# Will this change to a Trainium2 kernel pass its check?

The kernel runs 3 model parts in a row (switch, bloom560, glmedge) on the 8 cores of one Trainium2 chip. It is written with Tile and Bass and kept as a source tree under src/, which a build step joins into one file. The check builds it, runs it in the instruction-level simulator with the race detector on, and compares the outputs with a reference. The source before the change passes.

## The change

~~~diff
--- a/src/bloom560/plan.py
+++ b/src/bloom560/plan.py
@@ -13,7 +13,7 @@
     ),
     **stack(A0 + 22_016, ("zall2_0", [8, 6, 64], BF), ("zall2_1", [8, 6, 64], BF), ("mix2", [8, 128], BF), ("got2", [8, 128], BF)),
     **stack(A0 + 22_016, ("hid2", [32, 128], BF), ("h3t", [8, 128], BF), ("z3", [1024], BF)),
-    **stack(A0 + 38_944, ("y1b_0", [512], BF), ("y1b_1", [512], BF), ("brow2", [2, 1024], BF), end=A0 + 45_088),
+    **stack(A0 + 38_944, ("y1b", [1024], BF), ("brow2", [2, 1024], BF), end=A0 + 45_088),
     **stack(
         A0 + 47_136,
         ("slope2", [2], BF), ("ga2", [6], BF), ("ba2", [6], BF), ("gx2", [6], BF), ("bx2", [6], BF), ("ga2f", [6], F32), ("gx2f", [6], F32),
--- a/src/bloom560/sections.py
+++ b/src/bloom560/sections.py
@@ -36,9 +36,9 @@
     nc = k.nc
     with section(
         k, "bloom_mlp",
-        pe="ps zeros ones brow2 ident y0b got2 wo2 z3 h3t hid2 y1b_0 y1b_1 odd3h " + " ".join(f"wd2_{i}" for i in range(8)),
+        pe="ps zeros ones brow2 ident y0b got2 wo2 z3 h3t hid2 y1b odd3h " + " ".join(f"wd2_{i}" for i in range(8)),
         act="ps mv2 shift2 z3 h3t gm2f bm2f hid2 cols r3",
-        dve="st2 mv2 shift2 z3 h3t gm2f bm2f y1b_1 junk3 r3 odd3 odd3r odd3h strip3 own3 g3 g3f w3u",
+        dve="st2 mv2 shift2 z3 h3t gm2f bm2f junk3 r3 odd3 odd3r odd3h strip3 own3 g3 g3f w3u",
     ):
         late = load.load_down(k, (6, 7))
         gain = glm_load.load_gain(k)
--- a/src/glmedge/front.py
+++ b/src/glmedge/front.py
@@ -16,16 +16,16 @@
     nc, a, pe, v, s, dve, act = k.nc, k.a, k.pe, k.nc.vector, k.nc.scalar, k.dve, k.act
     (lo, mid), (_, hi) = HALVES
     pe.wait(v, done[0])
-    one = dve(v.tensor_copy(a.y1b_0[:], a.ps[:, lo:mid]))
-    finished(k, dve, "y1b_0")
+    one = dve(v.tensor_copy(a.y1b[:, lo:mid], a.ps[:, lo:mid]))
+    finished(k, dve, "y1b")
     dve.wait(v, one)
-    dve(mean_square(nc, v, a.junk3[:], a.y1b_0[:], R, a.r3[:, 0:1]))
+    dve(mean_square(nc, v, a.junk3[:], a.y1b[:, lo:mid], R, a.r3[:, 0:1]))
     pe.wait(s, done[1])
-    two = act(s.copy(a.y1b_1[:], a.ps[:, mid:hi]))
-    finished(k, act, "y1b_1")
+    two = act(s.copy(a.y1b[:, mid:hi], a.ps[:, mid:hi]))
+    finished(k, act, "y1b")
     act.wait(v, two)
     dve.wait(v, dve.n)
-    dve.wait(v, dve(mean_square(nc, v, a.junk3[:], a.y1b_1[:], R, a.r3[:, 1:2])))
+    dve.wait(v, dve(mean_square(nc, v, a.junk3[:], a.y1b[:, mid:hi], R, a.r3[:, 1:2])))
     dve.wait(s, dve(v.tensor_scalar(a.r3[:, 0:1], a.r3[:, 0:1], a.r3[:, 1:2], EPS, op0=ALU.add, op1=ALU.add)))
     act.wait(s, act(s.activation(a.r3[:, 0:1], a.r3[:, 0:1], ACTF.Ln)))
     return one, two, act(s.activation(a.r3[:, 0:1], a.r3[:, 0:1], ACTF.Exp, scale=-0.5))
@@ -38,9 +38,8 @@
     k.act.wait(nc.tensor, two)
     out = a.bank(2)
     for t in range(KT):
-        for rows, half in ((slice(0, 64), a.y1b_0), (slice(64, 128), a.y1b_1)):
-            for term in range(2):
-                last = nc.tensor.matmul(out[rows, 16 * t : 16 * t + 16], half[0:32, t::KT], a.odd3h[0:32, term, :], start=term == 0, stop=term == 1)
+        for term in range(2):
+            last = nc.tensor.matmul(out[:, 16 * t : 16 * t + 16], a.y1b[0:32, t::KT], a.odd3h[0:32, term, :], start=term == 0, stop=term == 1)
     pe.wait(v, pe(last))
     dve(v.tensor_copy(a.x4own[:], out[:, 0:128].rearrange("p (k j) -> p k j", k=KT)))
 
--- a/src/glmedge/mlp.py
+++ b/src/glmedge/mlp.py
@@ -38,7 +38,7 @@
 def down(k, hid):
     nc, a, pe = k.nc, k.a, k.pe
     for n in range(4):
-        last = nc.tensor.matmul(a.bank(BANKS[n]), a.own3[0:32, :], (a.y1b_0, a.y1b_1)[n % 2][0:32, :], start=True, stop=False)
+        last = nc.tensor.matmul(a.bank(BANKS[n]), a.own3[0:32, :], a.y1b[0:32, 512 * (n % 2) : 512 * (n % 2) + 512], start=True, stop=False)
     for n in range(4):
         for m in range(FT):
             k.dve.wait(nc.tensor, hid[m // 4])
@@ -51,6 +51,8 @@
     out = a.bank(3)[:, 0:256]
     for r in range(8):
         last = nc.tensor.matmul(out, a.ident[:], a.parts3[:, r, :], start=r == 0, stop=r == 7)
-    pe.wait(nc.scalar, pe(last))
+    added = pe(last)
+    pe.wait(nc.scalar, added)
     k.act(nc.scalar.copy(a.y2b[:], out))
+    return added
 
--- a/src/glmedge/plan.py
+++ b/src/glmedge/plan.py
@@ -3,7 +3,7 @@
     **stack(WO2, ("w3g", [2, 8, 768], BF), ("w3u", [2, 8, 768], BF), end=A0 + 22_016),
     **stack(WU2, ("wd3", [6, 2048], BF)),
     **stack(A0 + 22_016, ("part3", [8, 256], BF), ("parts3", [8, 256], BF)),
-    **stack(WU2 + 24_576, ("y2all", [8, 256], BF), ("y1all_0", [8, 512], BF), ("y1all_1", [8, 512], BF)),
+    **stack(WU2 + 24_576, ("y2all", [8, 256], BF), ("y1all", [8, 1024], BF)),
     **stack(A0 + 30_208, ("hid3", [6, 128], BF), ("gate3", [768], F32), ("y2b", [256], BF), ("junk3", [512], BF), ("x4own", [8, 16], BF), end=A0 + 38_400),
     **stack(A0 + 45_088, ("x4", [8, 8, 16], BF)),
     **stack(
--- a/src/glmedge/sections.py
+++ b/src/glmedge/sections.py
@@ -4,7 +4,7 @@
 def feed(k):
     with section(
         k, "glm_mlp",
-        pe="ps w3g w3u x4 own3 y1b_0 y1b_1 hid3 wd3 zeros",
+        pe="ps w3g w3u x4 own3 y1b hid3 wd3 zeros",
         act="ps gate3 part3",
         dve="ps gate3 hid3 part3",
     ):
@@ -14,5 +14,5 @@
 def finish(k):
     with section(k, "glm_sum", pe="ps ident parts3 zeros", act="ps y2b"):
         warm(k, 0, 12)
-        mlp.add_up(k)
+        k.pe.wait(k.nc.sync, mlp.add_up(k))
 
--- a/src/schedule.py
+++ b/src/schedule.py
@@ -20,12 +20,12 @@
         exchange(k, [(a.got2[:], a.mix2[:])], rearrange=HEADS)
         store_y0 = rows_to_rank0(k, a.y0b, None, k.outs[0])
         bloom.feed(k)
-        store_y1 = rows_to_rank0(k, a.y1b_0, a.y1all_0, k.outs[1][:, 0:512])
-        on_rank0(k, lambda: (store_y0(), store_y1()))
+        on_rank0(k, store_y0)
         exchange(k, [(a.x4[:], a.x4own[:])], repeat="R p k m -> S p R k m")
-        on_rank0(k, rows_to_rank0(k, a.y1b_1, a.y1all_1, k.outs[1][:, 512:1024]))
+        store_y1 = rows_to_rank0(k, a.y1b, a.y1all, k.outs[1])
         glm.feed(k)
         exchange(k, [(a.parts3[:], a.part3[:])], rearrange="R p S f -> S p R f")
         glm.finish(k)
+        on_rank0(k, store_y1)
         columns_to_rank0(k, a.y2b, a.y2all, k.outs[2])
 
~~~

## Review

The change merges y1b_0 and y1b_1 into y1b and y1all_0 and y1all_1 into y1all, and moves the rank 0 store. Which lines of src name these tiles or call rows_to_rank0, on_rank0 and finished?

~~~text
$ grep -rnE 'y1b|y1all|rows_to_rank0|on_rank0|finished|columns_to_rank0' src
src/bloom560/sections.py:3:from src.common.order import finished, section
src/bloom560/sections.py:18:        finished(k, k.dve, "z2t", "ps")
src/bloom560/sections.py:39:        pe="ps zeros ones brow2 ident y0b got2 wo2 z3 h3t hid2 y1b_0 y1b_1 odd3h " + " ".join(f"wd2_{i}" for i in range(8)),
src/bloom560/sections.py:41:        dve="st2 mv2 shift2 z3 h3t gm2f bm2f y1b_1 junk3 r3 odd3 odd3r odd3h strip3 own3 g3 g3f w3u",
src/bloom560/sections.py:52:        finished(k, k.pe, *(f"wu2_{i}" for i in range(8)))
src/bloom560/sections.py:60:        finished(k, k.dve, "x4own", "ps", "w3g")
src/bloom560/plan.py:16:    **stack(A0 + 38_944, ("y1b_0", [512], BF), ("y1b_1", [512], BF), ("brow2", [2, 1024], BF), end=A0 + 45_088),
src/switch/sections.py:5:from src.common.order import finished, section
src/switch/sections.py:79:        finished(k, k.act, "sent")
src/switch/sections.py:80:        finished(k, k.dve, "sent")
src/switch/sections.py:103:        finished(k, k.act, "back")
src/switch/sections.py:104:        finished(k, k.dve, "back")
src/schedule.py:2:from src.common.exchange import columns_to_rank0, exchange, on_rank0, rows_to_rank0
src/schedule.py:21:        store_y0 = rows_to_rank0(k, a.y0b, None, k.outs[0])
src/schedule.py:23:        store_y1 = rows_to_rank0(k, a.y1b_0, a.y1all_0, k.outs[1][:, 0:512])
src/schedule.py:24:        on_rank0(k, lambda: (store_y0(), store_y1()))
src/schedule.py:26:        on_rank0(k, rows_to_rank0(k, a.y1b_1, a.y1all_1, k.outs[1][:, 512:1024]))
src/schedule.py:30:        columns_to_rank0(k, a.y2b, a.y2all, k.outs[2])
src/common/order.py:16:def finished(k, counter, *names):
src/common/exchange.py:11:def on_rank0(k, work):
src/common/exchange.py:28:def rows_to_rank0(k, tile, every, out):
src/common/exchange.py:40:def columns_to_rank0(k, tile, every, out):
src/common/exchange.py:46:    on_rank0(k, store)
src/glmedge/sections.py:7:        pe="ps w3g w3u x4 own3 y1b_0 y1b_1 hid3 wd3 zeros",
src/glmedge/mlp.py:41:        last = nc.tensor.matmul(a.bank(BANKS[n]), a.own3[0:32, :], (a.y1b_0, a.y1b_1)[n % 2][0:32, :], start=True, stop=False)
src/glmedge/front.py:3:from src.common.order import finished
src/glmedge/front.py:19:    one = dve(v.tensor_copy(a.y1b_0[:], a.ps[:, lo:mid]))
src/glmedge/front.py:20:    finished(k, dve, "y1b_0")
src/glmedge/front.py:22:    dve(mean_square(nc, v, a.junk3[:], a.y1b_0[:], R, a.r3[:, 0:1]))
src/glmedge/front.py:24:    two = act(s.copy(a.y1b_1[:], a.ps[:, mid:hi]))
src/glmedge/front.py:25:    finished(k, act, "y1b_1")
src/glmedge/front.py:28:    dve.wait(v, dve(mean_square(nc, v, a.junk3[:], a.y1b_1[:], R, a.r3[:, 1:2])))
src/glmedge/front.py:41:        for rows, half in ((slice(0, 64), a.y1b_0), (slice(64, 128), a.y1b_1)):
src/glmedge/plan.py:6:    **stack(WU2 + 24_576, ("y2all", [8, 256], BF), ("y1all_0", [8, 512], BF), ("y1all_1", [8, 512], BF)),
~~~

The grep listed the users: front.py, mlp.py, three sections.py files, both plan.py files, schedule.py, exchange.py and order.py. How do rows_to_rank0, on_rank0 and exchange in exchange.py issue transfers and waits?

~~~text
$ cat -n src/common/exchange.py | sed -n '1,60p'
1	from concourse import mybir
2	from concourse.replica_groups import get_cc_xor_peer_info
3	from src.common.arena import BF
4	from src.common.kernel import CORES
5	def exchange(k, parts, **pattern):
6	    with k.tc.collective(replica_groups=CORES, shared_outs=[out for out, _ in parts], sems=len(parts) + 1) as cc:
7	        for (out, in_), sem in zip(parts, cc.sems):
8	            inc = cc.remote_dma_broadcast_einops(out, in_, remote_sem=sem, local_sem=cc.sems[-1], **pattern)
9	            cc.wait_inc(sem, inc, acquire=[out])
10	            cc.wait_inc(cc.sems[-1], k.nc.gpsimd.remote_dma_broadcast_local_sem_inc, acquire_for_writing=[in_], block_collective=True)
11	def on_rank0(k, work):
12	    for arm in k.tc.SwitchCoreId([mybir.EngineType.SP], n=128):
13	        if arm.logical % 8 == 0:
14	            work()
15	def to_rank0(k, tile, every, place):
16	    tc = k.tc
17	    with tc.collective(replica_groups=CORES, shared_outs=[every], sems=1, stream=tile.display_name) as cc:
18	        for arm in tc.SwitchCoreId([mybir.EngineType.Pool], n=128):
19	            rank = arm.logical % 8
20	            if rank:
21	                peer = get_cc_xor_peer_info(arm.logical, rank, node_id_4=arm.node_id_4)
22	                route = dict(pid=peer.peer_pid, routing_id=peer.peer_routing_id, dma_engine_mask=peer.peer_dma_mask)
23	                cc.remote_dma(place(rank), tile[:], remote_sem=cc.sems[0], **route)
24	                continue
25	            cc.wait_entry_barrier(synchronizes=[])
26	            masks = [get_cc_xor_peer_info(arm.logical ^ r, r, node_id_4=arm.node_id_4).peer_dma_mask for r in range(1, 8)]
27	            cc.wait_inc(cc.sems[0], sum(mask.bit_count() for mask in masks), acquire=[every])
28	def rows_to_rank0(k, tile, every, out):
29	    sync, n = k.nc.sync, tile.shape[1]
30	    through_hbm = every is None
31	    every = k.nc.dram_tensor(f"{tile.display_name}_all", [8, 128, n], BF) if through_hbm else every
32	    rows = out[:, :].rearrange("(b r j) f -> b j r f", b=4, r=8)
33	    sync.dma_start(out=rows[:, :, 0, :], in_=tile[:])
34	    def store():
35	        for b in range(4):
36	            part = every[1:, 32 * b : 32 * b + 32, :].rearrange("r j f -> j r f") if through_hbm else every[32 * b : 32 * b + 32, 1:, :]
37	            sync.dma_start(out=rows[b, :, 1:, :], in_=part)
38	    to_rank0(k, tile, every[:, :, :], (lambda rank: every[rank, :, :]) if through_hbm else (lambda rank: every[:, rank, :]))
39	    return store
40	def columns_to_rank0(k, tile, every, out):
41	    n = tile.shape[1]
42	    def store():
43	        k.nc.sync.dma_start(out=out[:, 0:n], in_=tile[:])
44	        k.nc.sync.dma_start(out=out[:, n:], in_=every[:, 1:, :].rearrange("p r f -> p (r f)"))
45	    to_rank0(k, tile, every[:], lambda rank: every[:, rank, :])
46	    on_rank0(k, store)
~~~

The same grep named order.py line 16 for finished, which the change now calls twice with the name y1b. How do finished and section record and release tiles?

~~~text
$ cat -n src/common/order.py | sed -n '1,80p'
1	from contextlib import contextmanager
2	class Counter:
3	    def __init__(self, tc, name, engine):
4	        self.sem, self.engine, self.n = tc.alloc_semaphore(name), engine, 0
5	        self.seen = {}
6	    def __call__(self, ins, by=1):
7	        ins.then_inc(self.sem, by)
8	        self.n += by
9	        return self.n
10	    def wait(self, engine, tick):
11	        if tick > self.seen.get(engine, 0):
12	            engine.wait_ge(self.sem, tick)
13	            self.seen[engine] = tick
14	    def reset(self):
15	        self.n, self.seen = 0, {}
16	def finished(k, counter, *names):
17	    k.early.setdefault((counter.sem, counter.n), []).extend(getattr(k.a, x)[:] for x in names)
18	@contextmanager
19	def section(k, name, **uses):
20	    counters = dict(pe=k.pe, act=k.act, dve=k.dve, pool=k.pool)
21	    for c in counters.values():
22	        c.reset()
23	    k.stream.reset()
24	    k.early, done = {}, {}
25	    with k.tc.tile_critical(name=name, done=done):
26	        yield
27	        for which, names in uses.items():
28	            c = counters[which]
29	            assert c.n, (name, which)
30	            done.setdefault((c.sem, c.n), []).extend(getattr(k.a, x)[:] for x in names.split())
31	        for key, tensors in (*k.early.items(), *k.stream.done.items()):
32	            done.setdefault(key, []).extend(tensors)
~~~

The same grep named schedule.py lines 21 to 30 for the stores that the change moves. What is the complete order of sections, exchanges and stores in that file?

~~~text
$ cat -n src/schedule.py | sed -n '1,40p'
1	from src.bloom560 import sections as bloom
2	from src.common.exchange import columns_to_rank0, exchange, on_rank0, rows_to_rank0
3	from src.glmedge import sections as glm
4	from src.switch import sections as switch
5	from src.switch.fallback import fallback
6	HEADS, ROWS = "R p S t -> S p R t", "R (S j) a f -> S (R j) a f"
7	def run(k):
8	    a = k.a
9	    with k.tc.manual_schedule():
10	        switch.attend(k)
11	        exchange(k, [(a.got1[:], a.mix1[:])], rearrange=HEADS)
12	        switch.dispatch(k)
13	        exchange(k, [(a.sent_in[:], a.sent[:])], rearrange=ROWS, sizes=dict(j=16))
14	        switch.expert(k)
15	        exchange(k, [(a.back_in[:], a.back[:])], rearrange=ROWS, sizes=dict(j=16))
16	        fallback(k)
17	        bloom.begin(k)
18	        exchange(k, [(out[:], a.z2t[:, c, :, :]) for c, out in enumerate((a.zall2_0, a.zall2_1))], repeat="R p k t -> S p R k t")
19	        bloom.attend(k)
20	        exchange(k, [(a.got2[:], a.mix2[:])], rearrange=HEADS)
21	        store_y0 = rows_to_rank0(k, a.y0b, None, k.outs[0])
22	        bloom.feed(k)
23	        store_y1 = rows_to_rank0(k, a.y1b_0, a.y1all_0, k.outs[1][:, 0:512])
24	        on_rank0(k, lambda: (store_y0(), store_y1()))
25	        exchange(k, [(a.x4[:], a.x4own[:])], repeat="R p k m -> S p R k m")
26	        on_rank0(k, rows_to_rank0(k, a.y1b_1, a.y1all_1, k.outs[1][:, 512:1024]))
27	        glm.feed(k)
28	        exchange(k, [(a.parts3[:], a.part3[:])], rearrange="R p S f -> S p R f")
29	        glm.finish(k)
30	        columns_to_rank0(k, a.y2b, a.y2all, k.outs[2])
~~~

Section passes its done map of semaphore counts to tile_critical (order.py 25 to 32), and exchange.py 17 to 27 put the arrivals in a collective with a stream. Where does lib define tile_critical, collective, SwitchCoreId and manual_schedule?

~~~text
$ grep -rnE 'def (tile_critical|collective|SwitchCoreId|manual_schedule|remote_dma|wait_inc|wait_entry_barrier|alloc_semaphore)|class .*Critical' lib/concourse
(library or docs, not printed)
~~~

Schedule.py 21 to 30 showed y1's rank 0 stores on SP ahead of glm.feed, and the diff puts the rank 0 store behind glm.finish. Which lines of src use the SP queue, nc.sync, or the Pool queue?

~~~text
$ grep -rnE 'sync|gpsimd|stream' src
src/bloom560/sections.py:47:        k.pe.wait(nc.sync, ticks[1])
src/bloom560/sections.py:53:        k.pe.wait(nc.sync, k.pe.n)
src/bloom560/attention.py:141:        k.pe.wait(k.nc.sync, k.pe.n)
src/bloom560/prepare.py:6:    a, g = k.a, k.nc.gpsimd
src/bloom560/prepare.py:19:    a, g, v, s, pool, dve, act = k.a, k.nc.gpsimd, k.nc.vector, k.nc.scalar, k.pool, k.dve, k.act
src/bloom560/load.py:4:    st, a, ins = k.stream, k.a, k.ins
src/bloom560/load.py:5:    k.pool.wait(k.nc.sync, zeros)
src/bloom560/load.py:15:    st, a, ins = k.stream, k.a, k.ins
src/bloom560/load.py:24:        k.stream.load(k.a.wo2, k.a.wo2[:, i : i + 4, :], w[:, i : i + 4, :])
src/bloom560/load.py:29:        k.stream.load(tile, tile[:], w[:, c, :])
src/bloom560/load.py:33:    return {c: k.stream.load(tile, tile[:], w[c, :, :, :]) for c, tile in tiles.items()}
src/bloom560/load.py:36:        k.stream.load(k.a.brow2, k.a.brow2[0:1, i, :], k.ins[f"bloom560_{name}"][:].unsqueeze(0))
src/switch/fallback.py:21:        nc.sync.dma_start(out=a.fw[:, 0, :, :], in_=gate[:, :, cols])
src/switch/fallback.py:22:        nc.sync.dma_start(out=a.fw[:, 1, :, :], in_=up[:, :, cols])
src/switch/fallback.py:23:        nc.sync.dma_start(out=a.fd[:], in_=down[:, m, :])
src/switch/sections.py:19:        ones = k.pool(nc.gpsimd.memset(a.v1[:, :, :, 64:65], 1.0))
src/switch/sections.py:21:            zeros = k.pool(nc.gpsimd.memset(tile[:], 0.0))
src/switch/sections.py:91:        tail = k.pool(nc.gpsimd.memset(a.hid1[:, :, experts.SLOTS :], 0.0))
src/switch/sections.py:94:        k.pe.wait(nc.sync, k.pe.n)
src/switch/sections.py:98:        k.pe.wait(nc.sync, k.pe.n)
src/switch/route.py:6:    g, st, a = k.ins["switch_gates"], k.stream, k.a
src/switch/front.py:9:        ticket = k.stream.load(k.a.x1all, k.a.x1all[:, 4 * half + i : 4 * half + i + 2, :], x[:, i : i + 2, :])
src/switch/front.py:31:    nc, a, s, g, act, pool = k.nc, k.a, k.nc.scalar, k.nc.gpsimd, k.act, k.pool
src/switch/load.py:5:    st, a, pb = k.stream, k.a, k.ins["switch_pos_bias"]
src/switch/load.py:14:            k.stream.load(wo1, wo1[rows, h::2, :], w[head, :, :, :])
src/switch/load.py:16:    k.stream.load(k.a.xo, k.a.xo[:], src(k.ins["switch_x"], k.pid_s * (32 * D), (256 * D, 4), (D, 32), (1, D)))
src/switch/load.py:23:            k.stream.load(tile, tile[:, n * i : n * i + n, :], w[:, n * i : n * i + n, :])
src/switch/qkv.py:11:    return {m: k.stream.load(a.w_raw, a.w_raw[:, m, :, :], ins[f"switch_w_{'qkv'[m]}"][:, :].rearrange("(p k) c -> p k c", p=128)) for m in names}
src/common/stream.py:4:        self.queue = tc.nc.sync
src/common/order.py:23:    k.stream.reset()
src/common/order.py:31:        for key, tensors in (*k.early.items(), *k.stream.done.items()):
src/common/constants.py:19:    a, g, pool = k.a, k.nc.gpsimd, k.pool
src/common/columns.py:9:    return k.stream.load(tile, tile[0:rows, 0:n], vec[first : first + rows * n].rearrange("(p c) -> p c", c=n))
src/common/columns.py:12:    return [k.stream.load(rows, rows[AT[name] : AT[name] + n, :], k.ins[name][:].rearrange("(c p) -> c p", p=128)) for name, n in TURNED]
src/common/exchange.py:10:            cc.wait_inc(cc.sems[-1], k.nc.gpsimd.remote_dma_broadcast_local_sem_inc, acquire_for_writing=[in_], block_collective=True)
src/common/exchange.py:17:    with tc.collective(replica_groups=CORES, shared_outs=[every], sems=1, stream=tile.display_name) as cc:
src/common/exchange.py:25:            cc.wait_entry_barrier(synchronizes=[])
src/common/exchange.py:29:    sync, n = k.nc.sync, tile.shape[1]
src/common/exchange.py:33:    sync.dma_start(out=rows[:, :, 0, :], in_=tile[:])
src/common/exchange.py:37:            sync.dma_start(out=rows[b, :, 1:, :], in_=part)
(53 lines in all)
~~~

The first grep named front.py lines 19 to 41 for the writers and readers of y1b. Which engines write and read each half, and which waits stand between them?

~~~text
$ cat -n src/glmedge/front.py | sed -n '1,60p'
1	import concourse.bass as bass
2	from src.common.kernel import ACTF, ALU
3	from src.common.order import finished
4	from src.common.norm import mean_square
5	from src.bloom560.outproj import HALVES
6	from src.glmedge.config import EPS, KT, R
7	def constants(k):
8	    a, g, v, pool = k.a, k.nc.gpsimd, k.nc.vector, k.pool
9	    pool.wait(g, pool(g.memset(a.strip3[:], 0.0)))
10	    g.affine_select(out=a.strip3[:], in_=a.strip3[:], pattern=[[-2, 240]], compare_op=ALU.not_equal, fill=1.0, base=223, channel_multiplier=1)
11	    pool.wait(g, pool(g.memset(a.odd3[:], 0.0)))
12	    return pool(g.affine_select(out=a.odd3[:], in_=a.odd3[:], pattern=[[-2, 16]], compare_op=ALU.not_equal, fill=1.0, base=-1, channel_multiplier=1))
13	def own_rows(k):
14	    return k.dve(k.nc.vector.tensor_copy(k.a.own3[:], k.a.strip3[:, bass.ds(112 - k.pid * 16, 128)]))
15	def round_rows(k, done):
16	    nc, a, pe, v, s, dve, act = k.nc, k.a, k.pe, k.nc.vector, k.nc.scalar, k.dve, k.act
17	    (lo, mid), (_, hi) = HALVES
18	    pe.wait(v, done[0])
19	    one = dve(v.tensor_copy(a.y1b_0[:], a.ps[:, lo:mid]))
20	    finished(k, dve, "y1b_0")
21	    dve.wait(v, one)
22	    dve(mean_square(nc, v, a.junk3[:], a.y1b_0[:], R, a.r3[:, 0:1]))
23	    pe.wait(s, done[1])
24	    two = act(s.copy(a.y1b_1[:], a.ps[:, mid:hi]))
25	    finished(k, act, "y1b_1")
26	    act.wait(v, two)
27	    dve.wait(v, dve.n)
28	    dve.wait(v, dve(mean_square(nc, v, a.junk3[:], a.y1b_1[:], R, a.r3[:, 1:2])))
29	    dve.wait(s, dve(v.tensor_scalar(a.r3[:, 0:1], a.r3[:, 0:1], a.r3[:, 1:2], EPS, op0=ALU.add, op1=ALU.add)))
30	    act.wait(s, act(s.activation(a.r3[:, 0:1], a.r3[:, 0:1], ACTF.Ln)))
31	    return one, two, act(s.activation(a.r3[:, 0:1], a.r3[:, 0:1], ACTF.Exp, scale=-0.5))
32	def turn(k, one, two, rstd):
33	    nc, a, pe, v, dve = k.nc, k.a, k.pe, k.nc.vector, k.dve
34	    k.act.wait(v, rstd)
35	    dve.wait(v, dve(v.tensor_scalar_mul(a.odd3r[:], a.odd3[:], a.r3[:, 0:1])))
36	    dve.wait(v, dve(v.tensor_copy(a.odd3h[:, 0, :], a.odd3r[:])))
37	    dve.wait(nc.tensor, dve(v.tensor_tensor(a.odd3h[:, 1, :], a.odd3r[:], a.odd3h[:, 0, :], op=ALU.subtract)))
38	    k.act.wait(nc.tensor, two)
39	    out = a.bank(2)
40	    for t in range(KT):
41	        for rows, half in ((slice(0, 64), a.y1b_0), (slice(64, 128), a.y1b_1)):
42	            for term in range(2):
43	                last = nc.tensor.matmul(out[rows, 16 * t : 16 * t + 16], half[0:32, t::KT], a.odd3h[0:32, term, :], start=term == 0, stop=term == 1)
44	    pe.wait(v, pe(last))
45	    dve(v.tensor_copy(a.x4own[:], out[:, 0:128].rearrange("p (k j) -> p k j", k=KT)))
~~~

The first grep named bloom560/sections.py lines 39 and 41, where section bloom_mlp lists y1b tiles. Which order of calls does feed hold, and who is done when?

~~~text
$ cat -n src/bloom560/sections.py | sed -n '1,65p'
1	from src.bloom560 import attention, front, load, mlp, outproj, prepare
2	from src.common.norm import LN_EXP
3	from src.common.order import finished, section
4	from src.common.warm import warm
5	from src.glmedge import front as glm_front
6	from src.glmedge import load as glm_load
7	from src.glmedge import mlp as glm_mlp
8	from src.switch import combine
9	def begin(k):
10	    with section(
11	        k, "bloom_norm",
12	        pe="ps comb back_in ident z2 zeros",
13	        act="ps y0b mv2 z2t",
14	        dve="y0b st2 mv2 z2 qa2 qb2 ka2 kb2 v2",
15	    ):
16	        warm(k, 6, 6)
17	        front.norm(k, *combine.combine(k))
18	        finished(k, k.dve, "z2t", "ps")
19	        prepare.pad(k)
20	def attend(k):
21	    with section(
22	        k, "bloom_attention",
23	        pe="ps ident wqkv2 zall2_0 zall2_1 vt2 qa2 qb2 ka2 kb2 cc2 future pt2 v2 nat2 zeros",
24	        act="ps bias2 qa2 ka2 qb2 vt2 v2 slr2 pt2 mix2",
25	        dve="ps bias2 qb2 kb2 alibi2 negm2 slr2 cc2 rec2 nat2",
26	        pool="strip3 odd3",
27	    ):
28	        glm_front.constants(k)
29	        def loads():
30	            load.load_up(k, (2, 7))
31	            load.load_row_biases(k)
32	            load.load_down(k, range(2, 6))
33	        warm(k, 3, 16)
34	        attention.attention(k, loads)
35	def feed(k):
36	    nc = k.nc
37	    with section(
38	        k, "bloom_mlp",
39	        pe="ps zeros ones brow2 ident y0b got2 wo2 z3 h3t hid2 y1b_0 y1b_1 odd3h " + " ".join(f"wd2_{i}" for i in range(8)),
40	        act="ps mv2 shift2 z3 h3t gm2f bm2f hid2 cols r3",
41	        dve="st2 mv2 shift2 z3 h3t gm2f bm2f y1b_1 junk3 r3 odd3 odd3r odd3h strip3 own3 g3 g3f w3u",
42	    ):
43	        late = load.load_down(k, (6, 7))
44	        gain = glm_load.load_gain(k)
45	        warm(k, 2, 12)
46	        ticks = outproj.project(k)
47	        k.pe.wait(nc.sync, ticks[1])
48	        loaded = glm_load.load_gate_up(k) | {"g": gain}
49	        ready = outproj.norm(k, ticks)
50	        glm_front.own_rows(k)
51	        gelu = mlp.up(k, ready)
52	        finished(k, k.pe, *(f"wu2_{i}" for i in range(8)))
53	        k.pe.wait(nc.sync, k.pe.n)
54	        glm_load.load_down(k)
55	        nc.scalar.preload_act_table_set(LN_EXP)
56	        glm_mlp.fold(k, loaded, "gate", range(8))
57	        glm_mlp.fold(k, loaded, "up", range(4))
58	        done = mlp.down(k, gelu, late)
59	        glm_front.turn(k, *glm_front.round_rows(k, done))
60	        finished(k, k.dve, "x4own", "ps", "w3g")
61	        glm_mlp.fold(k, loaded, "up", range(4, 8))
~~~

Order.py 25 gives tile_critical a done map. Where do the docs describe done, critical sections and what becomes of a section's semaphores at its end?

~~~text
$ grep -rnE 'tile_critical|done=|done map|critical section' docs
(library or docs, not printed)
~~~

The docs grep pointed to docs/trainium-docs/programming-models/02-tile.md lines 118 to 160 for critical sections and done. What do those lines require of a tile under several keys?

~~~text
$ cat -n docs/trainium-docs/programming-models/02-tile.md | sed -n '116,178p'
(library or docs, not printed)
~~~

Line 147 of 02-tile.md counts a tile listed under more than one key as finished once every such key is reached, so y1b also needs the last pe count of bloom_mlp. Open hazard: bytes under y1all until the later store. Glmedge/plan.py lines 4 and 6 put wd3 at WU2 and the y1all tiles past y2all at WU2 + 24_576. Where does src place WU2, WO2 and A0, and which tiles lie on them?

~~~text
$ grep -rnE 'W0|WU2|WD2|WO2|HALVES =|A0 =|CORES =|TileContext\(|collective_slots|def stack' src
src/bloom560/plan.py:1:from src.common.arena import A0, BF, F32, W0, WD2, WO2, WQ2, WU2, stack
src/bloom560/plan.py:3:    **{f"wd2_{c}": (WD2 + 8192 * c, [4, 1024], BF) for c in range(8)},
src/bloom560/plan.py:4:    **{f"wu2_{c}": (WU2 + 8192 * c, [4096], BF) for c in range(8)},
src/bloom560/plan.py:5:    **stack(WO2, ("wo2", [8, 1024], BF)),
src/bloom560/plan.py:7:    **stack(WU2 + 16_384, ("wext2", [3, 6, 128], BF), end=WU2 + 21_504),
src/bloom560/plan.py:8:    **stack(W0 + 57_344, ("alibi2", [2, 1024], F32), end=WU2),
src/bloom560/outproj.py:4:HALVES = ((0, 512), (512, 1024))
src/switch/plan.py:1:from src.common.arena import A0, BF, F32, I32, WD2, WU2, stack
src/switch/plan.py:3:E0 = WD2
src/switch/plan.py:4:N0 = WU2 + 37_376
src/switch/plan.py:6:    **stack(E0, ("w_e_gate", [6, 1536], BF), ("w_e_up", [6, 1536], BF), ("w_e_down", [12, 768], BF), end=WU2),
src/switch/plan.py:7:    **stack(N0, ("w_raw", [3, 6, 192], BF), ("w_qkv", [6, 3, 128], BF), ("wo1", [8, 768], BF), end=WU2 + 65_536),
src/switch/plan.py:8:    **stack(WU2 + 28_672, ("xo", [768], BF)),
src/switch/plan.py:9:    **stack(WU2 + 30_720, ("bias_a", [1920], BF), ("bias_b", [1408], BF), end=N0),
src/switch/plan.py:11:    **stack(WU2 + 24_576, ("rb1", [1024], F32)),
src/switch/plan.py:19:    **stack(WU2 + 21_504, ("junk_v", [768], BF), ("junk_s", [768], BF)),
src/switch/plan.py:36:    WU2 + 61_184,
src/switch/plan.py:42:    ("rank", [8], F32), ("val", [2, 2], F32), ("nrow", [2], F32), ("nrowb", [2], BF), ("cnt", [64], F32), ("selg", [2, 128], BF), ("ncmax", [12], F32), ("flag", [2], I32), end=WU2 + 65_536,
src/common/arena.py:5:W0 = 0
src/common/arena.py:6:WD2, WU2, WO2, WQ2 = 0, 65_536, 131_072, 147_456
src/common/arena.py:7:A0 = 158_208
src/common/arena.py:29:def stack(base, *items, end=BYTES):
src/common/kernel.py:6:CORES = [list(range(8))]
src/glmedge/plan.py:1:from src.common.arena import A0, BF, F32, WO2, WU2, stack
src/glmedge/plan.py:3:    **stack(WO2, ("w3g", [2, 8, 768], BF), ("w3u", [2, 8, 768], BF), end=A0 + 22_016),
src/glmedge/plan.py:4:    **stack(WU2, ("wd3", [6, 2048], BF)),
src/glmedge/plan.py:6:    **stack(WU2 + 24_576, ("y2all", [8, 256], BF), ("y1all_0", [8, 512], BF), ("y1all_1", [8, 512], BF)),
~~~

The grep closed most of the byte question: y1all spans WU2 + 28_672 to WU2 + 45_056, on wu2_3 to wu2_5 and switch tiles, short of WO2 where w3g begins. The lib grep named tile.py line 727 for wait_inc. Which order must hold between a wait without block_collective and the tile's reader on SP?

~~~text
$ cat -n lib/concourse/tile.py | sed -n '727,800p'
(library or docs, not printed)
~~~

Lines 737 to 761 of tile.py say that a marker without block_collective, on a semaphore that is not a kept one, itself executes nothing, and that accesses which this core makes afterwards to the buffers in acquire= wait for the arrivals. Does the changed kernel pass the check?

## Verdict

1. The change merges y1b and y1all, sends y1 once, behind the x4 exchange, and stores the rows gathered in y1all on SP behind glm_sum.
2. Bytes: bloom560/plan.py 16 keeps 2048 bytes for y1b before brow2. glmedge/plan.py 6 keeps y1all at WU2 + 28_672 to 45_056, over wu2_3 to wu2_5, past wd3 and below WO2. Closed.
3. Early send: y1b lies under the dve, act and pe keys. 02-tile.md 147 demands all. The pe key covers turn (front.py 43), which follows the DVE mean squares through odd3h (front.py 28 to 37). Closed.
4. Values: with HALVES 0, 512, 1024, column t + 8q of y1b gives row q, as the two 64-row matmuls did. down reads the same halves. Closed.
5. SP wait: schedule.py puts no SP work that PE needs behind store_y0; wd3 loads are in bloom_mlp (sections.py 54). The pe count is kept until the context closes (02-tile.md 157). A deadlock or count race is unlikely; the closing code was not read.
6. Late store: y1all is acquired (exchange.py 27), so SP waits for the arrivals (tile.py 739 to 742).
7. Weighs most: step 5. The likely outcome is a pass.

Forecast: passes.

## The check

~~~text
tile_stack_switch_bloom560_glmedge.py: 39 modules, 1581 lines
Relative error of output 0 in the simulator: 4.050e-03
Relative error of output 1 in the simulator: 6.750e-03
Relative error of output 2 in the simulator: 8.001e-03
1 passed
~~~

## What the pass rests on

The run passed with relative errors of 4.050e-03, 6.750e-03 and 8.001e-03, so no open hazard fired. The merged y1b has two writers and a local SP store. In bloom560/mlp.py, how far apart are done[0] and done[1], on which the two halves wait?

~~~text
$ cat -n src/bloom560/mlp.py | sed -n '1,60p'
1	from src.bloom560.config import FT, KT
2	from src.bloom560.outproj import HALVES, row_bias
3	from src.common.columns import turned
4	from src.common.kernel import ACTF
5	def up(k, ready):
6	    nc, a, pe, act, s = k.nc, k.a, k.pe, k.act, k.nc.scalar
7	    ticks = []
8	    for g in range(FT // 4):
9	        bank = a.bank(3 + g % 4)
10	        if g >= 4:
11	            act.wait(nc.tensor, ticks[g - 4])
12	        for m in range(4 * g, 4 * g + 4):
13	            for t in range(KT):
14	                if g == 0:
15	                    ready[t][0].wait(nc.tensor, ready[t][1])
16	                w = getattr(a, f"wu2_{t}")
17	                last = nc.tensor.matmul(bank[:, 128 * (m % 4) : 128 * (m % 4) + 128], w[:, 128 * m : 128 * m + 128], a.h3t[:, t, :], start=t == 0, stop=t == KT - 1)
18	        pe.wait(s, pe(last))
19	        for m in range(4 * g, 4 * g + 4):
20	            last = s.activation(a.hid2[:, m, :], bank[:, 128 * (m % 4) : 128 * (m % 4) + 128], ACTF.Gelu_apprx_tanh, bias=turned(a, "bloom560_b_up", m))
21	        ticks.append(act(last))
22	    return ticks
23	def down(k, ticks, late):
24	    nc, a = k.nc, k.a
25	    done = []
26	    for lo, hi in HALVES:
27	        row_bias(k, 1, lo)
28	        for m in range(FT):
29	            k.act.wait(nc.tensor, ticks[m // 4])
30	            if lo == 0 and m % 4 == 0 and m // 4 in late:
31	                nc.tensor.wait_ge(*late[m // 4])
32	            w = getattr(a, f"wd2_{m // 4}")
33	            last = nc.tensor.matmul(a.ps[:, lo:hi], a.hid2[:, m, :], w[:, m % 4, lo:hi], start=False, stop=m == FT - 1, skip_group_check=True)
34	        done.append(k.pe(last))
35	    return done
~~~

Lines 26 to 34 of bloom560/mlp.py put the second half's row_bias and its loop of 32 matmuls between done[0] and done[1], so y1b's second half is written later. The earlier grep named switch/plan.py. Which tiles in its first 44 lines lie at A0 + 38_944 to A0 + 40_992 before y1b?

~~~text
$ cat -n src/switch/plan.py | sed -n '1,44p'
1	from src.common.arena import A0, BF, F32, I32, WD2, WU2, stack
2	from src.switch.config import SLOTS
3	E0 = WD2
4	N0 = WU2 + 37_376
5	PLAN = {
6	    **stack(E0, ("w_e_gate", [6, 1536], BF), ("w_e_up", [6, 1536], BF), ("w_e_down", [12, 768], BF), end=WU2),
7	    **stack(N0, ("w_raw", [3, 6, 192], BF), ("w_qkv", [6, 3, 128], BF), ("wo1", [8, 768], BF), end=WU2 + 65_536),
8	    **stack(WU2 + 28_672, ("xo", [768], BF)),
9	    **stack(WU2 + 30_720, ("bias_a", [1920], BF), ("bias_b", [1408], BF), end=N0),
10	    **stack(A0, ("x1all", [8, 768], BF), ("h1t", [6, 1024], BF)),
11	    **stack(WU2 + 24_576, ("rb1", [1024], F32)),
12	    **stack(A0, ("s1", [2, 1024], F32), ("p1", [2, 1024], BF), ("pt1", [2, 1024], BF), ("nat1", [4, 64], BF)),
13	    **stack(A0 + 24_576, ("qa1", [1024], BF), ("k1", [1024], BF), ("v1", [8, 2, 65], BF), ("qb1", [512], BF), ("mix1", [8, 128], BF), ("got1", [8, 128], BF)),
14	    **stack(
15	        A0 + 35_872,
16	        ("sel", [2, 128], BF), ("comb", [2, 128], BF), ("compact", [2, 256], BF), ("expand", [2, 2, 128], BF),
17	        ("sent_in", [2, 768], BF), ("back_in", [2, 768], BF),
18	    ),
19	    **stack(WU2 + 21_504, ("junk_v", [768], BF), ("junk_s", [768], BF)),
20	    **stack(
21	        A0,
22	        ("h1", [768], BF), ("sent", [2, 768], BF), ("hc", [6, SLOTS], BF), ("hid1", [12, 192], BF), ("eo", [2, 768], BF),
23	        ("back", [2, 768], BF), ("relu1", [2, SLOTS], F32), end=A0 + 22_016,
24	    ),
25	    **stack(
26	        A0 + 48_160,
27	        ("r1", [8], F32), ("r1h", [8], BF), ("r1l", [8], BF), ("negm1", [12], F32), ("rec1", [4], F32), ("rr", [8], F32), ("rhl", [2], BF), end=A0 + 48_640,
28	    ),
29	}
30	FALLBACK = stack(
31	    A0 + 18_912,
32	    ("fh", [768], BF), ("ft", [6, 128], BF), ("facc", [768], F32), ("fw", [2, 6, 128], BF), ("fd", [768], BF), ("frelu", [128], F32),
33	    ("fhid", [128], BF), ("fgate", [1], F32), ("fterm", [2, 768], BF), end=A0 + 35_872,
34	)
35	ROUTE = stack(
36	    WU2 + 61_184,
37	    ("count", [256], F32),
38	    ("pos16", [2, 16], F32),
39	    ("row16", [2], F32),
40	    ("counti", [256], I32),
41	    ("gown", [8], BF), ("gownf", [8], F32), ("gall", [8, 8], BF), ("mown", [8], BF), ("mall", [8, 8], BF), ("mine", [8], BF), ("mexp", [8, 16], BF),
42	    ("rank", [8], F32), ("val", [2, 2], F32), ("nrow", [2], F32), ("nrowb", [2], BF), ("cnt", [64], F32), ("selg", [2, 128], BF), ("ncmax", [12], F32), ("flag", [2], I32), end=WU2 + 65_536,
43	)
~~~

Switch/plan.py lines 14 to 18 put sent_in at A0 + 35_872 + 512 + 512 + 1024 + 1024 = A0 + 38_944, exactly under y1b. Merging left one tile with two writers. If y1b is listed as finished at the DVE count alone, what does the check report for the local SP store, exchange.py line 33?

The merged y1b is finished only when its dve, act and pe keys are all reached. The act key covers the second half's copy by ACT (front.py 24); the pe key covers turn, which waits for that copy. With both gone, the dve key alone remains: SP's store at exchange.py 33 may start after the first copy, while the matmuls of mlp.py 27 to 33 for the second half still run. The second half then likely still holds bytes of sent_in, which the store should read.

~~~diff
--- a/src/bloom560/sections.py
+++ b/src/bloom560/sections.py
@@ -36,7 +36,7 @@
     nc = k.nc
     with section(
         k, "bloom_mlp",
-        pe="ps zeros ones brow2 ident y0b got2 wo2 z3 h3t hid2 y1b odd3h " + " ".join(f"wd2_{i}" for i in range(8)),
+        pe="ps zeros ones brow2 ident y0b got2 wo2 z3 h3t hid2 odd3h " + " ".join(f"wd2_{i}" for i in range(8)),
         act="ps mv2 shift2 z3 h3t gm2f bm2f hid2 cols r3",
         dve="st2 mv2 shift2 z3 h3t gm2f bm2f junk3 r3 odd3 odd3r odd3h strip3 own3 g3 g3f w3u",
     ):
--- a/src/glmedge/front.py
+++ b/src/glmedge/front.py
@@ -22,7 +22,6 @@
     dve(mean_square(nc, v, a.junk3[:], a.y1b[:, lo:mid], R, a.r3[:, 0:1]))
     pe.wait(s, done[1])
     two = act(s.copy(a.y1b[:, mid:hi], a.ps[:, mid:hi]))
-    finished(k, act, "y1b")
     act.wait(v, two)
     dve.wait(v, dve.n)
     dve.wait(v, dve(mean_square(nc, v, a.junk3[:], a.y1b[:, mid:hi], R, a.r3[:, 1:2])))
~~~

Bad read: the build should succeed, and the run should stop at SP's store of y1b, whose second half is likely to be reported as potentially conflicting with sent_in or as uninitialized. A race report on y1b is the less likely form.

~~~text
tile_stack_switch_bloom560_glmedge.py: 39 modules, 1580 lines
E   concourse.bass_interp.WorkerFailure: Worker process crashed during simulation: 1 (exit code 1), 2 (exit code 1), 3 (exit code 1), 4 (exit code 1), 5 (exit code 1), 6 (exit code 1), 7 (exit code 1), 8 (exit code 1)
E   Worker 1 raised RuntimeError: Attempt to read data for sbuf tensor timed_kernel/y1b_218 (id: 131) accessed memory that's potentially conflicting with
E     - timed_kernel/sent_in_133 (debug: Some(OpDebugInfo(OpDebugInfoData { op_name: None, tensorizer_id: None, filename: Some("tile_stack_switch_bloom560_glmedge.py"), lineno: Some(27), bass_funcname: Some("common_arena__Arena.__init__"), kernel_name: Some("test_tile_stack_switch_bloom560_glmedge:timed_kernel"), 
E    [len(self.mem_ids) = 172]
E   caused by RuntimeError: in instruction I-3300: OpDebugInfo(OpDebugInfoData { op_name: None, tensorizer_id: None, filename: Some("tile_stack_switch_bloom560_glmedge.py"), lineno: Some(153), bass_funcname: Some("common_exchange__rows_to_rank0"), kernel_name: Some("test_tile_stack_switch_bloom560_glmedge:timed_kernel"), 
E   (The other workers' errors are in this exception's `raised`, and on stderr.)
1 failed
~~~

## Why

In section bloom_mlp DVE copies the first half of y1b and ACT the second (front.py). The changed kernel lists y1b in done= under the counts of both copies and under the last pe count, which follows PE's wait for the ACT copy in turn. By 02-tile.md, a tile that done= lists under more than one key counts as finished once every such key is reached. This version passed. With the act and pe listings removed, the read of y1b in rows_to_rank0 met bytes potentially conflicting with sent_in, which switch/plan.py places at the same offset. That run does not separate the two listings, and no run isolates the later store or SP's wait in glm_sum.

In these runs y1b listed in bloom_mlp only at the count of its first copy failed, while both versions that passed, before and after the change, listed each y1b tile there under counts covering every copy into it.

Read before the verdict: src/common/exchange.py:1-60, src/common/order.py:1-80, src/schedule.py:1-40, src/glmedge/front.py:1-60, src/bloom560/sections.py:1-65, docs/trainium-docs/programming-models/02-tile.md:116-178, lib/concourse/tile.py:727-800.
